# Will this change to a Trainium2 kernel pass its check?

The kernel runs 3 model parts in a row (retnet, hunyuan, clip) on the 8 cores of one Trainium2 chip. It is written with Tile and Bass and kept as a source tree under src/, which a build step joins into one file. The check builds it, runs it in the instruction-level simulator with the race detector on, and compares the outputs with a reference. The source before the change passes.

## The change

~~~diff
--- a/src/hunyuan/layer.py
+++ b/src/hunyuan/layer.py
@@ -34,10 +34,9 @@
     head_tiles(L)
     qkv_tiles(L)
     L.nc.scalar.preload_act_table_set("natural_log_exp_and_others")
-def first_weights(L):
-    plan_qkv = plan_wqkv(L)
+def first_weights(L, _):
     L.wm01, plan_m01 = plan_wmod(L, "w_mod01", 0, 22 * 128, pieces=2)
-    L.stream.load(plan_qkv + plan_m01)
+    L.stream.load(plan_m01)
 def read_index(L):
     for engine in (L.nc.tensor, L.nc.vector):
         L.m.index(engine)
@@ -59,7 +58,7 @@
     finish_mod(L, L.m345[:, :, 2 * KT:3 * KT], 3, 4)
     split_gate(L)
 STEPS = {
-    "begin": begin, "heads": begin_heads, "cond": lambda L, _: silu_cond(L),
+    "w": first_weights, "wqkv": lambda L, _: L.stream.load(plan_wqkv(L)), "begin": begin, "heads": begin_heads, "cond": lambda L, _: silu_cond(L),
     "early": lambda L, _: turn_early_vectors(L), "bias": lambda L, _: spread_qkv_bias(L),
     "gains": lambda L, _: turn_head_vectors(L),
     "mod": lambda L, _: modulate(L, L.wm01, [slice(t, D, KT) for t in range(KT)], L.before.block, L.m01, "mod01"),
--- a/src/retnet/layer.py
+++ b/src/retnet/layer.py
@@ -20,7 +20,7 @@
     "ln": norm_stats, "gate": norm_gate, "M": send_mix, "T": turn_mix, "m": share_mix, "o": out_proj, "r": residual,
     "O": chain(out_proj, residual), "X": send_x1, "n": second_rms, "U": chain(up_proj, gelu),
     "t": turn_hid, "D": down_proj, "F": finish,
-    "seen": lambda L, _: L.stream.hold(L.x1r.values()),
+    "x": lambda L, b: L.stream.hold([L.x1r[b]]), "p": lambda L, b: L.stream.hold([L.recv[b]]),
 }
 def start(L):
     start_tiles(L)
@@ -40,17 +40,14 @@
     run(L, ORDER_ATTN, STEPS)
     L.stream.hold([L.gaT, L.cols])
     run(L, ORDER_LAST_MIX, STEPS)
-def feed_forward(L, loads):
+def feed_forward(L):
     ffn_tiles(L)
     later = [b for b in L.x1r if b not in EARLY]
     names = [f"x1_{b}" for b in later] + [f"part{b}" for b in L.recv]
     L.ffn_block = open_block(L, [*(L.x1r[b] for b in later), *L.recv.values()], names)
     share_mix(L, NB - 1)
-    mixed = list(L.mr.values())
-    L.stream.hold(mixed[:3])
-    loads()
     run(L, ORDER_FFN, STEPS)
-    L.stream.hold([*mixed[3:], *(L.x1r[b] for b in EARLY)])
+    L.stream.hold([*L.mr.values(), *(L.x1r[b] for b in EARLY)])
 def open_handover(L, names, also):
     L.y = L.take("own_rows", "y", [P, NB, CW], BF)
     L.handover = Handover(L, "handover.first", NB, CW)
--- a/src/schedule.py
+++ b/src/schedule.py
@@ -4,17 +4,17 @@
 from src.hunyuan.plan import modulation_tiles
 from src.retnet import layer as retnet
 BETWEEN = """
-r:D0 r:X5 h:begin0 r:n2 r:U2 h:cond0 r:D1 r:t2 r:F0 r:n3 r:U3 h:mod0 r:F1 r:D2 r:t3 r:n4 h:mo0 r:U4 h:early0 r:F2
+r:x3 r:x4 h:w0 r:D0 r:X5 h:begin0 r:x2 r:x5 h:wqkv0 r:n2 r:U2 h:cond0 r:D1 r:t2 r:F0 r:n3 r:U3 h:mod0 r:F1 r:D2 r:t3 r:n4 h:mo0 r:U4 h:early0 r:F2
 r:D3 r:t4 r:n5 h:mo1 r:U5
 """
 LAST = """
 h:heads0 h:rs0 h:rs1 r:D4 h:apply0 h:apply1 r:t5 h:finish0 r:F3 r:D5 h:turn0 h:mo2 h:rs2 r:F4 h:bias0 h:gains0
-h:qkv0 h:norm0 r:F5 h:mo3 h:rs3 h:qkv1 r:seen0
+h:qkv0 h:norm0 r:F5 h:mo3 h:rs3 h:qkv1 r:p0 r:p1 r:p2 r:p3 r:p4 r:p5
 """
 def first_layer(R, H):
     retnet.start(R)
     retnet.attention(R)
-    retnet.feed_forward(R, lambda: hunyuan.first_weights(H))
+    retnet.feed_forward(R)
     modulation_tiles(H)
     retnet.open_handover(R, ["mod01"], [H.m01])
     hunyuan.take_rows(H, R.handover, R.y)
~~~

## Review

The change moves the first weight loads of the second layer into the step order, splits the hold on the x1r tiles and adds holds on the recv tiles. This read of src/retnet/layer.py is to show what the steps, the feed-forward function and the holds look like before the change.

~~~text
$ cat -n src/retnet/layer.py | sed -n '1,80p'
1	from src.common.exchange import open_block
2	from src.common.handover import Handover
3	from src.common.names import BF, P
4	from src.common.order import chain, run
5	from src.retnet.config import CW, EARLY, NB, ORDER_ATTN, ORDER_FFN, ORDER_LAST_MIX
6	from src.retnet.ffn import (
7	    down_proj, finish, gelu, out_proj, residual, second_rms, send_x1, turn_hid, up_proj,
8	)
9	from src.retnet.loads import load_weights
10	from src.retnet.plan import attention_tiles, ffn_tiles, start_tiles
11	from src.retnet.project import evac_g, evac_v, g_proj, qk_quarter, rope, v_proj
12	from src.retnet.retention import fade_scores, norm_gate, norm_stats, scores, send_mix, share_mix, turn_mix, values
13	from src.retnet.start import startup
14	from src.retnet.stats import hold_pool, later_factors, row_stats, setup_fade, setup_tables
15	STEPS = {
16	    "f": later_factors, "W": load_weights,
17	    **{f"q{q}": qk_quarter(n) for n, q in enumerate("abcd")}, "qk": chain(*map(qk_quarter, range(4))),
18	    "v": v_proj, "g": g_proj,
19	    "rope": rope, "V": evac_v, "G": evac_g, "s": scores, "fade": fade_scores, "pv": values,
20	    "ln": norm_stats, "gate": norm_gate, "M": send_mix, "T": turn_mix, "m": share_mix, "o": out_proj, "r": residual,
21	    "O": chain(out_proj, residual), "X": send_x1, "n": second_rms, "U": chain(up_proj, gelu),
22	    "t": turn_hid, "D": down_proj, "F": finish,
23	    "seen": lambda L, _: L.stream.hold(L.x1r.values()),
24	}
25	def start(L):
26	    start_tiles(L)
27	    setup_tables(L)
28	    startup(L)
29	    hold_pool(L, 0)
30	    block = open_block(L, [L.xall], "x")
31	    hold_pool(L, 1)
32	    block.share(L.xall[:], L.xown[:], "x")
33	    L.sent_xt = block.trigger
34	    row_stats(L)
35	    setup_fade(L)
36	def attention(L):
37	    attention_tiles(L)
38	    names = [f"mix{b}" for b in L.mr] + [f"x1_{b}" for b in L.x1r]
39	    L.mix_block = open_block(L, [*L.mr.values(), *L.x1r.values()], names)
40	    run(L, ORDER_ATTN, STEPS)
41	    L.stream.hold([L.gaT, L.cols])
42	    run(L, ORDER_LAST_MIX, STEPS)
43	def feed_forward(L, loads):
44	    ffn_tiles(L)
45	    later = [b for b in L.x1r if b not in EARLY]
46	    names = [f"x1_{b}" for b in later] + [f"part{b}" for b in L.recv]
47	    L.ffn_block = open_block(L, [*(L.x1r[b] for b in later), *L.recv.values()], names)
48	    share_mix(L, NB - 1)
49	    mixed = list(L.mr.values())
50	    L.stream.hold(mixed[:3])
51	    loads()
52	    run(L, ORDER_FFN, STEPS)
53	    L.stream.hold([*mixed[3:], *(L.x1r[b] for b in EARLY)])
54	def open_handover(L, names, also):
55	    L.y = L.take("own_rows", "y", [P, NB, CW], BF)
56	    L.handover = Handover(L, "handover.first", NB, CW)
57	    L.handover.open([f"rows{b}" for b in range(NB)] + names, also)
58	def settle(L):
59	    L.handover.all_sent()
~~~

The lines show that feed_forward held the first three mr tiles before loads() and that step seen held all x1r tiles. This grep of src for stream and hold is to show who else uses the stream.

~~~text
$ grep -rnE 'stream|Stream|hold\(' src
src/retnet/layer.py:23:    "seen": lambda L, _: L.stream.hold(L.x1r.values()),
src/retnet/layer.py:41:    L.stream.hold([L.gaT, L.cols])
src/retnet/layer.py:50:    L.stream.hold(mixed[:3])
src/retnet/layer.py:53:    L.stream.hold([*mixed[3:], *(L.x1r[b] for b in EARLY)])
src/retnet/start.py:19:    with L.stream.section("startup", first_loads(L), done) as loaded:
src/retnet/loads.py:3:from src.common.stream import Load
src/retnet/loads.py:38:    L.stream.load([
src/hunyuan/layer.py:32:    L.stream.load(plan_cond(L) + bias_rows(L) + head_rows(L))
src/hunyuan/layer.py:40:    L.stream.load(plan_qkv + plan_m01)
src/hunyuan/layer.py:57:    L.stream.later("wm345", plan_m345 + plan_up(L), L.Vall)
src/hunyuan/layer.py:73:    "open": lambda L: L.stream.open_gate(L.gate, L.Vall, L.nc.gpsimd), "o": o_group,
src/hunyuan/layer.py:88:    L.stream.prefetch("text", [plan_m2, plan_text(L), plan_late_vectors(L) + plan_o])
src/hunyuan/layer.py:93:    L.gate = L.stream.gate("heads_arrived")
src/hunyuan/layer.py:96:    L.stream.prefetch("cross", [plan_cq, plan_co[:4], L.gate, plan_co[4:]])
src/hunyuan/layer.py:117:    L.stream.later("w_down", plan_down(L), L.rall)
src/hunyuan/loads.py:2:from src.common.stream import Load, Tiled
src/common/stream.py:13:class Stream:
src/common/stream.py:53:            self.hold([arrived])
src/common/stream.py:55:    def hold(self, tiles):
src/common/machine.py:3:from src.common.stream import Stream
src/common/machine.py:10:        self.stream = Stream(self)
src/common/machine.py:20:        self.ident, self.stream = m.ident, m.stream
src/common/vectors.py:3:from src.common.stream import Load
src/common/exchange.py:11:        how = dict(stream=f"turn{self.opened % STREAMS}" if self.opened else "first") | how
src/clip/layer.py:9:from src.clip.plan import clear_heads, head_tiles, stream_tiles
src/clip/layer.py:54:    L.stream.load(loads)
src/clip/layer.py:59:    stream_tiles(L)
src/clip/start.py:7:from src.common.stream import Load
src/clip/exchanges.py:19:    block = open_block(L, landing, [*kinds, *ArmBlock.READS], stream=None, alternate_barrier_sems=True)
src/clip/plan.py:47:def stream_tiles(L):
src/clip/loads.py:3:from src.common.stream import Load
src/clip/loads.py:12:    L.stream.prefetch("first", [load(name) for name in ("w_k", "w_v", "w_q")])
src/clip/loads.py:43:    ins, load = L.ins, lambda out, src, depth: L.stream.load([Load(out, src)], L.plan.due(), depth)
~~~

The grep listed the users of the stream and showed Stream is defined in src/common/stream.py. This read of that file is to show what hold does and on which engine.

~~~text
$ cat -n src/common/stream.py | sed -n '1,75p'
1	from contextlib import contextmanager
2	from dataclasses import dataclass
3	from src.common.names import BF, P
4	from src.common.order import after as start_after, seen_by
5	RING = 36
6	@dataclass
7	class Load:
8	    out: object
9	    src: object
10	    queue: str = "bulk"
11	    tile: object = None
12	    behind: object = None
13	class Stream:
14	    def __init__(self, m):
15	        self.m, nc = m, m.nc
16	        self.ring = [m.tc.alloc_semaphore(f"load{i}") for i in range(RING)]
17	        self.turn, self.flight = 0, []
18	        self.queues = {"bulk": nc.sync, "small": nc.scalar, "own": nc.gpsimd}
19	    @contextmanager
20	    def section(self, name, groups, done):
21	        loads = {n: group for n, group in groups.items() if isinstance(group, list)}
22	        assert len(loads) <= RING
23	        sems = {n: self.ring[(self.turn + i) % RING] for i, n in enumerate(loads)}
24	        self.turn += len(loads)
25	        for n, group in loads.items():
26	            tiles = {id(load.tile): load.tile for load in group if load.tile is not None}
27	            done[sems[n], 16 * len(group)] = list(tiles.values())
28	        with self.m.nc.named_scope("load_" + name), self.m.tc.tile_critical(name=name, done=done):
29	            for n, group in groups.items():
30	                if n not in loads:
31	                    self.queues["bulk"].wait_ge(group, 1)
32	                    continue
33	                for load in group:
34	                    queue, src = self.queues[load.queue], load.src() if callable(load.src) else load.src
35	                    if load.behind:
36	                        queue.wait_ge(sems[load.behind], 16 * len(loads[load.behind]))
37	                    queue.dma_start(out=load.out, in_=src).then_inc(sems[n], 16)
38	            yield sems
39	    def prefetch(self, name, plan):
40	        with self.section("load_" + name, dict(enumerate(plan)), {}):
41	            pass
42	    def load(self, loads, after=None, depth=None):
43	        for load in loads:
44	            one = self.queues[load.queue].dma_start(out=load.out, in_=load.src)
45	            if after is not None:
46	                start_after(self.m, one, after)
47	            if depth and len(self.flight) >= depth:
48	                start_after(self.m, one, self.flight[-depth], reason="limit the weight loads in flight")
49	            if depth:
50	                self.flight.append(one)
51	    def later(self, name, loads, arrived):
52	        with self.m.nc.named_scope("load_" + name):
53	            self.hold([arrived])
54	            self.load(loads)
55	    def hold(self, tiles):
56	        seen_by(self.queues["bulk"], tiles)
57	    def gate(self, name):
58	        return self.m.tc.alloc_semaphore(name)
59	    def open_gate(self, gate, tile, engine):
60	        seen_by(engine, [tile]).then_inc(gate, 1)
61	class Tiled:
62	    def __init__(self, L, area, n, cols, per):
63	        self.per = per
64	        cuts = [(k0, min(per, n - k0)) for k0 in range(0, n, per)]
65	        self.chunks = [(k0, k, L.at(area, area, [P, k, cols], BF, 2 * cols * k0)) for k0, k in cuts]
66	    def row(self, kt):
67	        return self.chunks[kt // self.per][2][:, kt % self.per, :]
68	    def loads(self, src):
69	        return [Load(t[:], src[:, k0:k0 + k, :], tile=t) for k0, k, t in self.chunks]
~~~

This read of src/common/order.py is to show how run and weave call the steps.

~~~text
$ cat -n src/common/order.py | sed -n '1,60p'
1	from src.common.names import DATA
2	def run(L, order, steps):
3	    for word in order.split():
4	        name = word.rstrip("0123456789")
5	        steps[name](L, *map(int, word[len(name):]))
6	def weave(order, layers):
7	    for word in order.split():
8	        name, step = word.split(":")
9	        L, steps = layers[name]
10	        run(L, step, steps)
11	def chain(*steps):
12	    def all_of_them(L, *digits):
13	        for step in steps:
14	            step(L, *digits)
15	    return all_of_them
16	def scoped(fn):
17	    def step(L, *args, **kw):
18	        tag = fn.__name__ + "_".join(str(a) for a in args if isinstance(a, (int, str)))
19	        with L.nc.named_scope(tag):
20	            return fn(L, *args, **kw)
21	    return step
22	def after(m, later, earlier, reason="loads go between the exchanges"):
23	    m.tc.add_manual_dep(later.ins, earlier.ins.name, DATA, reason=reason)
24	def beside(m, later, earlier, reason="other quadrants of the PSUM bank"):
25	    m.tc.declare_no_dep(later.ins, earlier.ins, reason=reason)
26	def seen_by(engine, tiles):
27	    return engine.keepalive_nop([engine.lower_ap(t[:]) for t in tiles])
~~~

The lines show hold to be a keepalive no-op on the bulk queue's engine nc.sync that reads the tiles, and weave to call steps in word order. The grep showed the loads being planned in src/hunyuan/layer.py with plan functions. This read of src/hunyuan/loads.py is to show where plan_wqkv and plan_wmod place their tiles.

~~~text
$ cat -n src/hunyuan/loads.py | sed -n '1,80p'
1	from src.common.names import BF, P
2	from src.common.stream import Load, Tiled
3	from src.common.tiles import row_of
4	from src.common.vectors import Stack
5	from src.hunyuan.config import D, D_TXT, E, HID, HT, KT, SL
6	def plan_cond(L):
7	    L.cond = L.keep("cond", [1, SL], BF)
8	    return [Load(L.cond[:], L.ins["cond"][:, :], "small", L.cond)]
9	def plan_wmod(L, area, c0, n, pieces=1):
10	    m = n // pieces
11	    src, out, plan, late = L.ins["w_mod"], [], [], []
12	    for i in range(pieces):
13	        wa = L.at(area, "wma", [P, m], BF, 4 * i * m)
14	        wb = L.at(area, "wmb", [48, m], BF, 4 * i * m + 2 * m)
15	        cols = slice(c0 + i * m, c0 + i * m + m)
16	        plan.append(Load(wa[:], src[0:128, cols], tile=wa))
17	        late.append(Load(wb[:], src[128:176, cols], tile=wb))
18	        out.append((wa, wb))
19	    return out, plan + late
20	def plan_wqkv(L):
21	    for i in range(3):
22	        L.wqkv[i] = L.take("w_qkv", "wqkv", [P, KT, SL], BF)
23	    return [Load(L.wqkv[i][:], L.ins[n].rearrange("(p t) n -> p t n", t=KT), tile=L.wqkv[i])
24	            for i, n in enumerate(("w_q", "w_k", "w_v"))]
25	def plan_text(L):
26	    L.memx = L.at("text", "memx", [P, 2, D_TXT], BF)
27	    L.wckv = L.at("text", "wckv", [P, 2, 8, SL], BF, 8192)
28	    weights = [Load(L.wckv[:, i, :, :], L.ins[n].rearrange("(p t) n -> p t n", t=8), tile=L.wckv)
29	               for i, n in enumerate(("w_ck", "w_cv"))]
30	    return [Load(L.memx[:], L.ins["mem"].rearrange("(t p) n -> p t n", p=P), tile=L.memx), *weights]
31	def plan_square(L, name, rows="(t p) n -> p t n", per=2):
32	    w = Tiled(L, name, KT, D, per)
33	    return w, w.loads(L.ins[name].rearrange(rows, p=P))
34	def plan_up(L):
35	    L.wup = Tiled(L, "w_up", KT, HID, 3)
36	    return L.wup.loads(L.ins["w_up"].rearrange("(t p) n -> p t n", p=P))
37	def plan_down(L):
38	    L.wdn = Tiled(L, "w_down", HT, D, 2)
39	    return L.wdn.loads(L.ins["w_down"].rearrange("(t p) n -> p t n", p=P))
40	def bias_rows(L):
41	    ins = L.ins
42	    L.bm01r = L.take("bias_rows", "bm01r", [1, 2 * D], BF)
43	    L.bqkvr = L.take("bias_rows", "bqkvr", [1, 3 * SL], BF)
44	    return [Load(L.bm01r[:], row_of(ins["b_mod"][0:2 * D]), "small")] + [
45	        Load(L.bqkvr[:, i * SL:(i + 1) * SL], row_of(ins[n]), "small") for i, n in enumerate(("b_q", "b_k", "b_v"))]
46	def head_rows(L):
47	    ins, heads = L.ins, Stack(L, "keep", "headT", 20, E)
48	    L.heads = heads
49	    return [heads.load(n, row_of(ins[n]), 1, queue="small") for n in ("g_qn", "g_kn", "g_cqn", "g_ckn")] + [
50	        heads.load("b_cq", ins["b_cq"].rearrange("(h e) -> h e", e=E), 16, queue="small")]
51	def plan_late_vectors(L):
52	    ins, vec, loads = L.ins, Stack(L, "keep", "vecT", 83), []
53	    L.vec = vec
54	    for name, lo in (("b_mod", 2 * D), ("b_o", 0), ("b_co", 0), ("b_down", 0), ("b_up", 0)):
55	        n = ins[name].shape[0] // 128 - lo // 128
56	        loads.append(vec.load(name, ins[name][lo:lo + 128 * n].rearrange("(m p) -> m p", p=128), n))
57	    L.bckv = L.keep("bckv", [P, 2 * SL], BF)
58	    return loads + [Load(L.bckv[:, i * SL:(i + 1) * SL], row_of(ins[n]).to_broadcast([P, SL]), tile=L.bckv)
59	                    for i, n in enumerate(("b_ck", "b_cv"))]
~~~

The order file shows that word digits become arguments, so x3, w0 and p0 match the parameters of their steps. This read of src/retnet/plan.py is to show where x1r, recv, mr and the ffn tiles lie.

~~~text
$ cat -n src/retnet/plan.py | sed -n '1,80p'
1	from src.common.arena import Tenant
2	from src.common.machine import Layer
3	from src.common.names import BF, CORES, F32, P, U16
4	from src.retnet.config import CW, D, DK, DV, EARLY, FIRST, GRANULES, H, KD, LATER_W, NB, NE, NJ, T, X1_W
5	MIX_ROOM = H * NE * P * 2
6	ROOM_OWN, ROOM_GA8, ROOM_XST = 0, 1088, 2048
7	ROOM_XR = 3 * MIX_ROOM
8	ROOM_CS = 5 * MIX_ROOM
9	ROOM_GAP = ROOM_CS + 3072
10	ROOM_ONES = ROOM_GAP + 3072
11	ROOM_SQ = ROOM_ONES + 1024
12	LATE_ROOM = 3 * MIX_ROOM
13	XT_ROOM = KD * P * 2
14	X1_ROOM = 4 * XT_ROOM
15	SUM_ROOM = 3 * XT_ROOM
16	TILES = (
17	    "rs rv leps qk_ps v_ps g_ps qk V sg st_ps pT mix_ps ln mixg mixT mr o_ps x1 x1b x1s x1r rs2 u_ps hid hidT recv "
18	    "wdn"
19	)
20	RINGS = {
21	    **{n: ("small", [P, 1], F32, 2) for n in ("ve", "negm", "rstd", "shift", "ss2", "mse2", "rs2")},
22	    "bn": ("small", [P, 6], F32, 2), "mv": ("small", [P, 2], F32, 2), "x1b": ("small", [P, CW], BF, 2),
23	    "x1junk": ("small", [P, CW], BF, 1), "mixT": ("small", [P, NE, P], BF, 4), "x1s": ("small", [P, X1_W], U16, 3),
24	    "sg": ("right", [P, DV], BF, 3), "pT": ("right", [P, NB, P], BF, 2), "mixg": ("right", [P, DV], BF, 2),
25	    "hid": ("hid", [P, DV], BF, 2), "hidT": ("hidT", [P, NE, P], BF, 3), "part": ("ffn", [P, D], BF, 3),
26	}
27	class RetNet(Layer):
28	    def __init__(self, m, ins, out):
29	        super().__init__(m, Tenant(m.arena, "retnet"), ins, out)
30	        for name in TILES.split():
31	            setattr(self, name, {})
32	        self.rings = {n: self.mem.ring(area, n, *how) for n, (area, *how) in RINGS.items()}
33	def landing(L, name, shape, dtype, offset):
34	    late = offset >= LATE_ROOM
35	    return L.at("landing_late" if late else "landing", name, shape, dtype, offset - late * LATE_ROOM)
36	def start_tiles(L):
37	    take, at = L.take, L.at
38	    land = lambda *how: landing(L, *how)
39	    L.ones = land("ones", [P, 512], BF, ROOM_ONES)
40	    L.gap = land("gap", [P, T], F32, ROOM_GAP)
41	    L.neghalf = take("keep", "neghalf", [P, 1])
42	    L.gaT = take("keep", "gaT", [P, CORES, NJ])
43	    L.cols = take("keep", "own_cols", [P, 2 * NJ + 1])
44	    L.gmT, L.ld = L.cols[:, NJ:2 * NJ], L.cols[:, 2 * NJ:2 * NJ + 1]
45	    L.sums = take("keep", "sums", [P, len(FIRST), GRANULES])
46	    L.mse, L.rs, L.rv, L.leps, L.mse16 = (take("keep", n, [P, NB]) for n in ("mse", "rs", "rv", "leps", "mse16"))
47	    L.xs = take("keep", "xs", [P, NB, CW], BF)
48	    L.xr = land("xr", [P, len(FIRST), D], BF, ROOM_XR)
49	    L.cs = [land(n, [P, NB, P], BF, ROOM_CS + i * 1536) for i, n in enumerate(("cos_rows", "sin_rows"))]
50	    L.turn = [take("proj", n, [P, NB, P], BF) for n in ("cosT", "sinT")]
51	    L.ga8 = land("ga8", [CORES, CW], BF, ROOM_GA8)
52	    L.own = land("own_rows", [1, 2 * CW + 2], BF, ROOM_OWN)
53	    L.squares = land("squares", [P, 2 * CW], BF, ROOM_SQ)
54	    L.xT = {b: at("xts", f"xT{b}", [P, CORES, NJ, P], BF, b * XT_ROOM) for b in FIRST}
55	    L.xown = land("xown", [P, LATER_W], U16, ROOM_XST)
56	    L.xall = at("xts", "xall", [P, CORES, LATER_W], U16, len(FIRST) * XT_ROOM)
57	    for name, n in (("wq", DK), ("wk", DK), ("wv", DV), ("wg", DV)):
58	        setattr(L, name, take("proj", name, [P, CORES, NJ, n], BF))
59	    L.rope_parts = [L.mem.ring("proj", f"rope{i}", [P, 2, P], F32, 1) for i in range(4)]
60	def attention_tiles(L):
61	    L.wo = L.take("w_o", "wo", [P, H, NE, CW], BF)
62	    L.wup = L.take("w_up", "wup", [P, CORES, NJ, DV], BF)
63	    for b in range(NB):
64	        L.mr[b] = landing(L, f"mr{b}", [P, H, NE, P], BF, b * MIX_ROOM)
65	    for b in EARLY:
66	        L.x1r[b] = L.take("early", f"x1r{b}", [P, CORES, X1_W], U16)
67	def x1_tile(L, b):
68	    if b in EARLY:
69	        return L.take("keep", f"x1_{b}", [P, CW])
70	    return L.at("xts", f"x1_{b}", [P, CW], F32, X1_ROOM + b * 1024)
71	def ffn_tiles(L):
72	    for b in range(NB):
73	        L.recv[b] = L.take("ffn", f"recv{b}", [P, CORES, CW], BF)
74	        if b not in EARLY:
75	            L.x1r[b] = L.take("x1", f"x1r{b}", [P, CORES, X1_W], U16)
~~~

EARLY, ORDER_FFN and NB come from src/retnet/config.py. This read of that file is to show which x1 tiles are early and in which order the rest of the steps run.

~~~text
$ cat -n src/retnet/config.py | sed -n '1,60p'
1	from src.common.names import ALL_AXES, CORES, P
2	T, D, H, DK, DV = 768, 2048, 8, 256, 512
3	NB = T // P
4	KD = D // P
5	CW = D // CORES
6	NJ = CW // P
7	NE = DV // P
8	EPS_RMS = 1e-6
9	EPS_LN = 1e-5
10	def input_shard_spec():
11	    cols = (None, ALL_AXES)
12	    return {
13	        "w_q": cols, "w_k": cols, "w_v": cols, "w_g": cols, "w_o": cols, "w_up": cols, "w_down": (ALL_AXES, None),
14	        "g_m": (ALL_AXES,), "log_decay": (ALL_AXES,),
15	    }
16	FIRST = (0, 1, 2)
17	LATER = NB - len(FIRST)
18	LATER_W = LATER * (NJ * P + 2)
19	X1_W = NJ * P + 2
20	GR = 4
21	GRANULES = CORES * NJ // GR
22	EARLY = (0, 1)
23	LOADS_BULK = "xa g0 v0 xb g1 v1 x1 g2 v2 g3 v3 x2 g4 v4 g5 v5 x3 g6 v6 g7 v7 cos sin q0 k0 q1 k1"
24	LOADS_SMALL = "ga gm ld"
25	XPARTS = {"xa": (0, 2, 0), "xb": (2, 3, 0), "x1": (0, 3, 1), "x2": (0, 3, 2), "x3": (0, 3, 3)}
26	XS_AFTER = "v4"
27	WARM = 4, 1
28	ORDER_START = """
29	x0.0 x0.1 w1 g0.0 g0.1 v0.0 v0.1 x0.2 g1.0 g1.1 g0.2 v0.2 g1.2 v1.0 v1.1 x1.0 v1.2 x1.1
30	g2.0 x1.2 g2.1 v2.0 v2.1 g2.2 v2.2 g3.0 g3.1 v3.0 x2.0 v3.1 x2.1 g3.2 x2.2 v3.2
31	g4.0 g4.1 g4.2 v4.0 v4.1 v4.2 g5.0 g5.1 x3.0 g5.2 v5.0 x3.1 v5.1 x3.2 v5.2
32	g6.0 own g6.1 g6.2 t3 v6.0 t4 v6.1 t5 v6.2 g7.0 r0 g7.1 g7.2 v7.0 r1 v7.1 v7.2
33	"""
34	ORDER_ATTN = """
35	W0 V0 G0 V1 G1 V2 G2 rope0 qa1 qb1 s0 fade0 qc1 pv0 ln0 qd1 rope1 gate0
36	qa2 qb2 qc2 M0 s1 fade1 qd2 pv1 ln1 rope2 gate1 qk3 T1 s2 fade2 f0 rope3
37	v3 V3 pv2 ln2 gate2 m1 s3 fade3 g3 G3 M2 pv3 ln3 gate3
38	qa4 qb4 qc4 M3 qd4 rope4 v4 V4 s4 fade4 g4 G4 pv4 ln4
39	qk5 gate4 M4 rope5 O0 v5 V5 X0 O1 s5 fade5 g5 G5 X1
40	"""
41	ORDER_LAST_MIX = "pv5 ln5 o2 gate5 r2 T5"
42	ORDER_FFN = "O3 n0 X2 U0 X3 O4 t0 n1 U1 X4 O5 t1"
43	SUM_ON_PE = (4, 5)
~~~

The stream lines showed that hold takes lists of tiles. This grep is to show every line in src that names x1r, recv or mr, so that writers and readers of these tiles can be followed.

~~~text
$ grep -rnE '\b(x1r|recv|mr|ffn_block|mix_block)\b' src
src/retnet/layer.py:23:    "seen": lambda L, _: L.stream.hold(L.x1r.values()),
src/retnet/layer.py:38:    names = [f"mix{b}" for b in L.mr] + [f"x1_{b}" for b in L.x1r]
src/retnet/layer.py:39:    L.mix_block = open_block(L, [*L.mr.values(), *L.x1r.values()], names)
src/retnet/layer.py:45:    later = [b for b in L.x1r if b not in EARLY]
src/retnet/layer.py:46:    names = [f"x1_{b}" for b in later] + [f"part{b}" for b in L.recv]
src/retnet/layer.py:47:    L.ffn_block = open_block(L, [*(L.x1r[b] for b in later), *L.recv.values()], names)
src/retnet/layer.py:49:    mixed = list(L.mr.values())
src/retnet/layer.py:53:    L.stream.hold([*mixed[3:], *(L.x1r[b] for b in EARLY)])
src/retnet/plan.py:17:    "rs rv leps qk_ps v_ps g_ps qk V sg st_ps pT mix_ps ln mixg mixT mr o_ps x1 x1b x1s x1r rs2 u_ps hid hidT recv "
src/retnet/plan.py:64:        L.mr[b] = landing(L, f"mr{b}", [P, H, NE, P], BF, b * MIX_ROOM)
src/retnet/plan.py:66:        L.x1r[b] = L.take("early", f"x1r{b}", [P, CORES, X1_W], U16)
src/retnet/plan.py:73:        L.recv[b] = L.take("ffn", f"recv{b}", [P, CORES, CW], BF)
src/retnet/plan.py:75:            L.x1r[b] = L.take("x1", f"x1r{b}", [P, CORES, X1_W], U16)
src/retnet/ffn.py:9:    L.o_ps[b] = summed(L, "o", [P, CW], [(L.mr[b][:, h, j, :], L.wo[:, h, j, :]) for h in range(H) for j in range(NE)])
src/retnet/ffn.py:24:    (L.mix_block if b in EARLY else L.ffn_block).share(L.x1r[b][:], L.x1s[b][:], f"x1_{b}")
src/retnet/ffn.py:27:    L.nc.vector.reduce_sum(out=ss[:], in_=L.x1r[b][:, :, NJ * P:].bitcast(F32).rearrange("p c o -> p (c o)"), axis=AXX)
src/retnet/ffn.py:33:        (L.x1r[b][:, c, j * P:(j + 1) * P].bitcast(BF), L.wup[:, c, j, :]) for c in range(CORES) for j in range(NJ)])
src/retnet/ffn.py:45:    L.ffn_block.send(L.recv[b][:], part[:], f"part{b}", rearrange="R p (S n) -> S p R n", sizes={"n": CW})
src/retnet/ffn.py:47:    add, recv = L.nc.vector.tensor_tensor, L.recv[b]
src/retnet/ffn.py:49:        total = summed(L, "sum", [P, CW], [(L.ident[:], recv[:, c, :]) for c in range(CORES)])[:]
src/retnet/ffn.py:52:        add(out=t[:], in0=recv[:, 0:4, :], in1=recv[:, 4:8, :], op=ALU.add)
src/retnet/retention.py:42:    L.mix_block.share(L.mr[b][:], L.mixT[b][:], f"mix{b}")
src/hunyuan/layer.py:125:    L.recv = [L.take("recv", "recv", [P, 8, SL], BF) for _ in range(NT)]
src/hunyuan/layer.py:129:    L.down_block = L.handover.open([f"{n}{tt}" for n in ("recv", "rows") for tt in range(NT)], also=L.recv)
src/hunyuan/layer.py:133:            yield Cost(("dve", 2.5), needs=[("recv", tt - 2)], sets=("landed", tt - 2), lag=5.0, rank=0)
src/hunyuan/layer.py:136:            yield Cost(("pe", 4.3), ("act", 0.6), sets=("recv", tt), lag=4.0 + tt, rank=0)
src/hunyuan/ffn.py:71:    L.down_block.send(L.recv[tt][:], part[:], f"recv{tt}", rearrange="R p (S n) -> S p R n", sizes={"n": SL})
src/hunyuan/ffn.py:75:    r, o, t4 = L.recv[tt], L.o.next(), L.t4.next()
src/common/memory.py:54:143200  16896  hunyuan.recv          hunyuan.down      hunyuan.down
src/common/memory.py:76:105952  7680   clip.recv             hunyuan.down      clip.layers
src/common/arms.py:9:    def __init__(self, arm, recv):
src/common/arms.py:16:        self._recv = recv
src/clip/norm.py:42:    x, part, recv = L.t[f"x_{ch.name}"], L.t[f"part_{ch.name}"], L.t[f"recv{which}_{ch.name}"]
src/clip/norm.py:47:    product(L, ps[:], [(ident, recv[:, j]) for j in range(GROUP - 1)], opens=False)
src/clip/layer.py:63:    yield Cost(("pool", 0.1), needs=[("recv", 1)])
src/clip/layer.py:65:    yield Cost(("pool", 1.0), needs=[("recv", 5)], sets="free")
src/clip/exchanges.py:16:        landing += [L.t[f"{n}{w}_{ch.name}"][:] for n in ("h", "recv") for w in "am"]
src/clip/exchanges.py:24:    L.exchanges.scatter(("part", ch.name), L.t[f"part_{ch.name}"], L.t[f"recv{which}_{ch.name}"])
src/clip/plan.py:51:            L.tile("recv_c" if ch.name == "c" else "recv", f"recv{which}_{ch.name}", [P, GROUP - 1, MT, ch.own], BF)
~~~

The grep showed a table in src/common/memory.py with offset, size, area and first and last phases. This read is to show where w_qkv, w_mod01, x1, ffn, w_up and the landing areas lie, and whose lifetimes overlap.

~~~text
$ cat -n src/common/memory.py | sed -n '1,80p'
1	STAGES = (
2	    "retnet.start retnet.attention retnet.ffn retnet.down retnet.last "
3	    "hunyuan.qkv hunyuan.attention hunyuan.query hunyuan.cross hunyuan.up hunyuan.down clip.start clip.layers"
4	).split()
5	END = 212832
6	PLAN = """
7	0       256    ident                 retnet.start      clip.layers
8	
9	256     9632   retnet.keep           retnet.start      retnet.last
10	9888    24672  retnet.xts            retnet.start      retnet.last
11	34560   56320  retnet.proj           retnet.start      retnet.attention
12	34560   36864  retnet.ffn            retnet.ffn        retnet.last
13	90880   20480  retnet.right          retnet.start      retnet.attention
14	86624   2048   retnet.hid            retnet.ffn        retnet.last
15	88704   16512  retnet.x1             retnet.ffn        retnet.down
16	105216  3072   retnet.hidT           retnet.ffn        retnet.last
17	111360  7840   retnet.small          retnet.start      retnet.last
18	119200  11328  retnet.early          retnet.start      retnet.ffn
19	130528  16384  retnet.w_o            retnet.start      retnet.ffn
20	146912  16384  retnet.w_up           retnet.start      retnet.down
21	163296  24576  retnet.landing        retnet.start      retnet.attention
22	187872  24576  retnet.landing_late   retnet.start      retnet.ffn
23	
24	108288  3072   own_rows              retnet.down       hunyuan.qkv
25	188256  24576  handover.first        retnet.down       hunyuan.qkv
26	113632  16896  handover.second       hunyuan.down      clip.start
27	
28	256     33728  hunyuan.heads         hunyuan.qkv       hunyuan.cross
29	33984   384    hunyuan.rstd          hunyuan.cross     hunyuan.up
30	34560   13824  hunyuan.text          hunyuan.qkv       hunyuan.attention
31	34560   11072  hunyuan.own           hunyuan.query     hunyuan.up
32	45632   2112   hunyuan.x2tok         hunyuan.query     hunyuan.down
33	48384   30976  hunyuan.w_o           hunyuan.qkv       hunyuan.query
34	48384   16896  hunyuan.w_up          hunyuan.cross     hunyuan.up
35	65280   8448   hunyuan.part          hunyuan.up        hunyuan.down
36	79360   8448   hunyuan.residual      hunyuan.query     hunyuan.up
37	71424   6688   hunyuan.bias_rows     retnet.down       retnet.last
38	79360   7040   hunyuan.z             retnet.last       hunyuan.qkv
39	88672   8288   hunyuan.qkv           retnet.last       hunyuan.attention
40	97280   15936  hunyuan.scores        hunyuan.attention hunyuan.attention
41	88992   17856  hunyuan.cross         hunyuan.query     hunyuan.cross
42	88992   5632   hunyuan.down          hunyuan.up        hunyuan.down
43	208736  2112   hunyuan.o             hunyuan.down      hunyuan.down
44	96160   2112   hunyuan.xb            hunyuan.up        hunyuan.up
45	106848  4608   hunyuan.up            hunyuan.up        hunyuan.up
46	113632  5632   hunyuan.w_mod2        hunyuan.qkv       hunyuan.qkv
47	119264  11264  hunyuan.norm          retnet.down       hunyuan.qkv
48	113632  16896  hunyuan.gathered      hunyuan.query     hunyuan.up
49	130528  12672  hunyuan.keep          retnet.down       hunyuan.down
50	143200  16896  hunyuan.hT            retnet.last       hunyuan.qkv
51	163296  11616  hunyuan.w_qkv         retnet.ffn        hunyuan.qkv
52	143200  30976  hunyuan.w_co          hunyuan.attention hunyuan.cross
53	174880  2112   hunyuan.mixT          hunyuan.query     hunyuan.query
54	143200  16896  hunyuan.recv          hunyuan.down      hunyuan.down
55	174912  11264  hunyuan.w_mod01       retnet.ffn        retnet.last
56	176992  30976  hunyuan.w_cq          hunyuan.attention hunyuan.query
57	176992  16896  hunyuan.w_mod345      hunyuan.cross     hunyuan.cross
58	193888  5632   hunyuan.gate          hunyuan.cross     hunyuan.up
59	208736  2112   hunyuan.x1b           hunyuan.query     hunyuan.query
60	176992  16896  hunyuan.w_down        hunyuan.up        hunyuan.down
61	199520  9216   hunyuan.hid           hunyuan.up        hunyuan.down
62	
63	256     20480  clip.w_qkv            hunyuan.up        clip.layers
64	20736   2560   clip.masks            hunyuan.up        clip.layers
65	23296   2048   clip.small            hunyuan.up        clip.layers
66	25344   6400   clip.part             hunyuan.down      clip.layers
67	31744   2240   clip.first            hunyuan.up        clip.start
68	33984   10240  clip.normed           hunyuan.down      clip.start
69	33984   14208  clip.mlp              clip.layers       clip.layers
70	48384   25600  clip.w_up             clip.start        clip.layers
71	73984   12800  clip.h                hunyuan.down      clip.layers
72	86784   1920   clip.recv_c           hunyuan.down      clip.layers
73	88704   6400   clip.norm             clip.start        clip.layers
74	95328   2560   clip.voth             hunyuan.down      clip.layers
75	98272   7680   clip.w_o              hunyuan.up        clip.layers
76	105952  7680   clip.recv             hunyuan.down      clip.layers
77	113632  25600  clip.w_down           clip.layers       clip.layers
78	139232  19456  clip.softmax          clip.start        clip.layers
79	160096  15360  clip.yall             hunyuan.up        clip.layers
80	176992  7040   clip.heads            clip.start        clip.layers
~~~

The areas show w_qkv at 163296 and w_mod01 at 174912 inside retnet.landing at 163296; the closing hold of the mr tiles precedes step w0. The grep listed lines of src/retnet/ffn.py that read x1r, recv and mr. This read is to show which engine runs each of these steps and what they write.

~~~text
$ cat -n src/retnet/ffn.py | sed -n '1,70p'
1	from src.common.names import ACTF, ALU, AXX, BF, CORES, F32, P
2	from src.common.norms import sum_squares
3	from src.common.products import summed, turn_strided
4	from src.common.tiles import spread
5	from src.retnet.config import CW, D, DV, EARLY, H, NE, NJ, SUM_ON_PE
6	from src.retnet.plan import SUM_ROOM, x1_tile
7	from src.retnet.stats import mean_square, pow_half
8	def out_proj(L, b):
9	    L.o_ps[b] = summed(L, "o", [P, CW], [(L.mr[b][:, h, j, :], L.wo[:, h, j, :]) for h in range(H) for j in range(NE)])
10	def residual(L, b):
11	    nc = L.nc
12	    L.x1b[b], L.x1[b] = L.rings["x1b"].next(), x1_tile(L, b)
13	    for out in (L.x1b[b], L.x1[b]):
14	        nc.vector.tensor_tensor(out=out[:], in0=L.o_ps[b][:], in1=L.xs[:, b, :], op=ALU.add)
15	    L.x1s[b] = L.rings["x1s"].next()
16	    sum_squares(L, L.rings["x1junk"].next()[:], L.x1[b][:], L.x1s[b][:, NJ * P:].bitcast(F32))
17	def send_x1(L, b):
18	    ps = L.bank("x1", [P, NJ, P], BF)
19	    turn_strided(L, ps, L.x1b[b], NJ)
20	    L.nc.vector.tensor_tensor(
21	        out=L.x1s[b][:, 0:NJ * P].bitcast(BF).rearrange("p (j t) -> p j t", t=P), in0=ps[:],
22	        in1=spread(L.gmT, P), op=ALU.mult,
23	    )
24	    (L.mix_block if b in EARLY else L.ffn_block).share(L.x1r[b][:], L.x1s[b][:], f"x1_{b}")
25	def second_rms(L, b):
26	    ss, mse = L.rings["ss2"].next(), L.rings["mse2"].next()
27	    L.nc.vector.reduce_sum(out=ss[:], in_=L.x1r[b][:, :, NJ * P:].bitcast(F32).rearrange("p c o -> p (c o)"), axis=AXX)
28	    mean_square(L, mse[:], ss[:])
29	    L.rs2[b] = L.rings["rs2"].next()
30	    pow_half(L, L.rs2[b][:], mse[:])
31	def up_proj(L, b):
32	    L.u_ps[b] = summed(L, "u", [P, DV], [
33	        (L.x1r[b][:, c, j * P:(j + 1) * P].bitcast(BF), L.wup[:, c, j, :]) for c in range(CORES) for j in range(NJ)])
34	def gelu(L, b):
35	    L.hid[b] = L.rings["hid"].next()
36	    L.nc.scalar.activation(L.hid[b][:], L.u_ps[b][:], ACTF.Gelu_apprx_tanh, scale=L.rs2[b][:])
37	def turn_hid(L, b):
38	    L.hidT[b] = L.rings["hidT"].next()
39	    turn_strided(L, L.bank("hidT", [P, NE, P], BF), L.hid[b], NE, L.hidT[b])
40	def down_proj(L, b):
41	    part = L.rings["part"].next()
42	    for n in range(0, D, 512):
43	        ps = summed(L, "d", [P, 512], [(L.hidT[b][:, j, :], L.wdn[j][:, n:n + 512]) for j in range(NE)])
44	        L.nc.scalar.copy(part[:, n:n + 512], ps[:])
45	    L.ffn_block.send(L.recv[b][:], part[:], f"part{b}", rearrange="R p (S n) -> S p R n", sizes={"n": CW})
46	def finish(L, b):
47	    add, recv = L.nc.vector.tensor_tensor, L.recv[b]
48	    if b in SUM_ON_PE:
49	        total = summed(L, "sum", [P, CW], [(L.ident[:], recv[:, c, :]) for c in range(CORES)])[:]
50	    else:
51	        t = L.at("xts", f"sum{b}", [P, 4, CW], F32, SUM_ROOM)
52	        add(out=t[:], in0=recv[:, 0:4, :], in1=recv[:, 4:8, :], op=ALU.add)
53	        add(out=t[:, 0:2, :], in0=t[:, 0:2, :], in1=t[:, 2:4, :], op=ALU.add)
54	        add(out=t[:, 0, :], in0=t[:, 0, :], in1=t[:, 1, :], op=ALU.add)
55	        total = t[:, 0, :]
56	    y = L.y[:, b, :]
57	    add(out=y, in0=total, in1=L.x1[b][:], op=ALU.add)
58	    L.handover.send(b, y, slice(0, CW), f"rows{b}")
~~~

The place of the moved loads and holds is known, but the exact meaning of the no-op is not. This grep of docs is to show which page describes keepalive no-ops, collectives or streams.

~~~text
$ grep -rnE 'keepalive|collective\(|shared_outs|stream=|block_collective|acquire|happens-before|transitive' docs
(library or docs, not printed)
~~~

The grep pointed to docs/trainium-docs/programming-models/02-tile.md. This read of lines 20 to 69 of that page is to show when bytes pass between overlapping tiles.

~~~text
$ cat -n docs/trainium-docs/programming-models/02-tile.md | sed -n '20,69p'
(library or docs, not printed)
~~~

The Tile page says of a tile placed with offset= that its first write waits for the last use of the tiles that were written there before it.

## Verdict

1. The change moves the w_mod01 and w_qkv loads from feed_forward to BETWEEN, after holds of x1r3, x1r4, then x1r2, x1r5; it drops seen0 and adds holds of recv0 to recv5.
2. Bytes: w_qkv (163296, 11616) and w_mod01 (174912, 11264) end at 186176, inside landing, where mr0 to mr2 lie. Before, mixed[:3] was held first; now all mr tiles are held at the end of feed_forward, still ahead of w0. handover.first starts at 188256, so the tiles taken in between do not meet w_qkv and w_mod01.
3. Readers: mod0 stands after w0, and qkv0 after wqkv0.
4. Dropped seen0: hunyuan.qkv (88672) overlaps x1r2. By the Tile page, the first write of a tile placed with offset= waits for the last use of the tiles that were written there before it, so U2 and n2, which read x1r2, still guard it. The x1r0 and x1r1 hold stays in feed_forward.
5. Deadlock, the heaviest risk: nc.sync now waits for x1_5 before wqkv. X3, X4 and X5 are written before begin0, D5 before p5, and no send among them needs the moved loads, so no cycle appears.
6. Semaphores: the slot lists of the collectives are unchanged. The detector's treatment of the new recv waits was not read; it stays open and is weighed as unlikely.

Forecast: passes.

## The check

~~~text
tile_stack_retnet_hunyuan_clip_b.py: 49 modules, 2858 lines
Relative error of output 0 in the simulator: 4.580e-03
Relative error of output 1 in the simulator: 5.368e-03
Relative error of output 2 in the simulator: 6.732e-03
1 passed
~~~

## What the pass rests on

The check passed, so the question is which order carries it; the Tile page named, for a tile placed with offset=, a first write waiting for the last use of the tiles that were written there before it. This read is to show the changed lines of the steps and of feed_forward as they now stand.

~~~text
$ cat -n src/retnet/layer.py | sed -n '15,52p'
15	STEPS = {
16	    "f": later_factors, "W": load_weights,
17	    **{f"q{q}": qk_quarter(n) for n, q in enumerate("abcd")}, "qk": chain(*map(qk_quarter, range(4))),
18	    "v": v_proj, "g": g_proj,
19	    "rope": rope, "V": evac_v, "G": evac_g, "s": scores, "fade": fade_scores, "pv": values,
20	    "ln": norm_stats, "gate": norm_gate, "M": send_mix, "T": turn_mix, "m": share_mix, "o": out_proj, "r": residual,
21	    "O": chain(out_proj, residual), "X": send_x1, "n": second_rms, "U": chain(up_proj, gelu),
22	    "t": turn_hid, "D": down_proj, "F": finish,
23	    "x": lambda L, b: L.stream.hold([L.x1r[b]]), "p": lambda L, b: L.stream.hold([L.recv[b]]),
24	}
25	def start(L):
26	    start_tiles(L)
27	    setup_tables(L)
28	    startup(L)
29	    hold_pool(L, 0)
30	    block = open_block(L, [L.xall], "x")
31	    hold_pool(L, 1)
32	    block.share(L.xall[:], L.xown[:], "x")
33	    L.sent_xt = block.trigger
34	    row_stats(L)
35	    setup_fade(L)
36	def attention(L):
37	    attention_tiles(L)
38	    names = [f"mix{b}" for b in L.mr] + [f"x1_{b}" for b in L.x1r]
39	    L.mix_block = open_block(L, [*L.mr.values(), *L.x1r.values()], names)
40	    run(L, ORDER_ATTN, STEPS)
41	    L.stream.hold([L.gaT, L.cols])
42	    run(L, ORDER_LAST_MIX, STEPS)
43	def feed_forward(L):
44	    ffn_tiles(L)
45	    later = [b for b in L.x1r if b not in EARLY]
46	    names = [f"x1_{b}" for b in later] + [f"part{b}" for b in L.recv]
47	    L.ffn_block = open_block(L, [*(L.x1r[b] for b in later), *L.recv.values()], names)
48	    share_mix(L, NB - 1)
49	    run(L, ORDER_FFN, STEPS)
50	    L.stream.hold([*L.mr.values(), *(L.x1r[b] for b in EARLY)])
51	def open_handover(L, names, also):
52	    L.y = L.take("own_rows", "y", [P, NB, CW], BF)
~~~

The lines show the hold of all mr tiles at line 50, written before step w0, and the recv hold at line 23, written after both loads. This run is to show what the build or the simulator does when the hold of mr0 alone stands behind the w_qkv load on nc.sync.

The choice under test is the order on nc.sync: the hold of the mr tiles is written ahead of the w_qkv load, whose tiles start at 163296, the bytes of mr0. The hold is a use of mr0, and by the Tile page the first write of a w_qkv tile, placed with offset=, waits for the last use of the tiles that were written there before it. With the mr0 hold moved to step p, behind that load on the same engine in written order, the load should wait for the hold and the hold for the load, so the build should find the cycle.

~~~diff
--- a/src/retnet/layer.py
+++ b/src/retnet/layer.py
@@ -20,7 +20,7 @@
     "ln": norm_stats, "gate": norm_gate, "M": send_mix, "T": turn_mix, "m": share_mix, "o": out_proj, "r": residual,
     "O": chain(out_proj, residual), "X": send_x1, "n": second_rms, "U": chain(up_proj, gelu),
     "t": turn_hid, "D": down_proj, "F": finish,
-    "x": lambda L, b: L.stream.hold([L.x1r[b]]), "p": lambda L, b: L.stream.hold([L.recv[b]]),
+    "x": lambda L, b: L.stream.hold([L.x1r[b]]), "p": lambda L, b: L.stream.hold([L.recv[b], L.mr[0]]),
 }
 def start(L):
     start_tiles(L)
@@ -47,7 +47,7 @@
     L.ffn_block = open_block(L, [*(L.x1r[b] for b in later), *L.recv.values()], names)
     share_mix(L, NB - 1)
     run(L, ORDER_FFN, STEPS)
-    L.stream.hold([*L.mr.values(), *(L.x1r[b] for b in EARLY)])
+    L.stream.hold([*list(L.mr.values())[1:], *(L.x1r[b] for b in EARLY)])
 def open_handover(L, names, also):
     L.y = L.take("own_rows", "y", [P, NB, CW], BF)
     L.handover = Handover(L, "handover.first", NB, CW)
~~~

A deadlock at the build is likely: Tile's scheduler should report that a w_qkv load on nc.sync waits for a slot on whose bytes mr0 is live; a later no-op on nc.sync holds mr0, and the simulator should not start.

~~~text
tile_stack_retnet_hunyuan_clip_b.py: 49 modules, 2858 lines
E   concourse.bass_interp.DeadlockException: Deadlock detected!
E   Tile wqkv_268_1821 (needed by I-1824, InstDMACopy from src/common/stream.py:44) is waiting for a slot of tag 'offset=163296 bytes=3872 bufs=1 align_bytes=32' of pool 'arena' (bufs=1); live tiles on the bytes of that tag's free slots: mr0_43_616.
E   If tiles on the same bytes must be live at the same time, give one of them other bytes, for example with offset= or a larger ring window.
Core 0 deadlocked waiting for tile slot wqkv_268_1821 (space=SB, bytes=495616, tag=Some("offset=163296 bytes=3872 bufs=1 align_bytes=32_arena_95")) in I-1824
(cores stuck: [0]; every core's waits and its program are in check.log)
1 failed
~~~

## Why

In the changed src/retnet/layer.py, `feed_forward` holds all `mr` tiles on `nc.sync` ahead of step `wqkv0`, which writes the `w_qkv` loads on that engine. Area `hunyuan.w_qkv` starts at 163296, where `mr0` lies. For SBUF or PSUM tiles placed with `offset=`, 02-tile.md says that the first write of one waits until earlier-written tiles on the same bytes have been used for the last time. The second run took `mr0` out of that hold and added it to step `p`, behind the loads; the build stopped with a `wqkv` tile waiting for a slot while `mr0` was live. The runs do not isolate whether a hold of `mr0` is needed, nor what the new `x1r` and `recv` holds do. With the `mr0` hold written ahead of the `w_qkv` loads on `nc.sync` the kernel passed; with it behind them, the build deadlocked.

Read before the verdict: src/retnet/layer.py:1-80, src/common/stream.py:1-75, src/common/order.py:1-60, src/hunyuan/loads.py:1-80, src/retnet/plan.py:1-80, src/retnet/config.py:1-60, src/common/memory.py:1-80, src/retnet/ffn.py:1-70, docs/trainium-docs/programming-models/02-tile.md:20-69.
